# Will this change to a Trainium2 kernel pass its check?

The kernel runs 3 model parts in a row (electra, cnx2, lstm) on the 8 cores of one Trainium2 chip. It is written with Tile and Bass and kept as a source tree under src/, which a build step joins into one file. The check builds it, runs it in the instruction-level simulator with the race detector on, and compares the outputs with a reference. The source before the change passes.

## The change

~~~diff
--- a/src/common/map.py
+++ b/src/common/map.py
@@ -5,7 +5,7 @@
 def place(a):
     small = a.stack(0, constants.PLAN + cnx2.CONSTS + cnx2.SHARED + lstm.CONSTS)
     weights = a.stack(small, electra.WEIGHTS)
-    assert a.stack(small, lstm.MLP) <= weights
+    assert a.stack(small, lstm.MLP + lstm.POST_ROWS) <= weights
     kept = a.stack(weights, electra.KEPT + cnx2.MAIL + cnx2.KEPT)
     state = a.stack(kept, lstm.STATE)
     bridge = a.stack(state, electra.CONSTS + electra.BRIDGE)
--- a/src/common/stream.py
+++ b/src/common/stream.py
@@ -8,7 +8,7 @@
         self.env, self.at, self.used, self.own = env, 0, {}, 0
         self.ring = [env.tc.alloc_semaphore(f"load{i}") for i in range(RING)]
     def enter(self):
-        self.used = {}
+        self.used, self.here = {}, {}
     def issue(self, s, loads, queue=None, gate=None):
         eng, marks = queue or self.env.nc.sync, []
         if gate:
@@ -29,5 +29,9 @@
             self.start(s, self.env.nc.gpsimd, load, self.env.tc.alloc_semaphore(f"pload{self.own}"), LOADED)
     def start(self, s, eng, load, sem, count):
         eng.dma_start(out=load.dst, in_=load.src).then_inc(sem, LOADED)
+        self.here.setdefault(load.name, []).append((sem, count))
         s.done_at.setdefault((sem, count), []).append(self.env.arena[load.name][:])
+    def hold(self, engine, name):
+        for sem, count in self.here.get(name, []):
+            engine.wait_ge(sem, count)
 
--- a/src/electra/back.py
+++ b/src/electra/back.py
@@ -101,9 +101,9 @@
     a, nc = env.arena, env.nc
     with section(env, "e_back") as s:
         marks, residual = mix_out(env, s)
+        for b in range(2):
+            prepare.cols(env, s, b, (3, b))
         hid = up(env, s, marks)
-        for b in range(2):
-            prepare.cols(env, s, b, (2, b))
         prepare.diagonals(env, s, 0, 0, 7)
         prepare.fold_down(env, s, 0)
         marks, y0 = down(env, s, hid, residual)
--- a/src/electra/front.py
+++ b/src/electra/front.py
@@ -71,11 +71,11 @@
     mix = a["e_mixT"]
     with section(env, "e_attend") as s:
         pe, act, dve, pool = s.pe, s.act, s.dve, s.pool
-        mail = Mail(env, "e_mix")
+        mail = env.mix_mail = Mail(env, "e_mix")
         s.lines(mail.arrived, mail.sent)
         nc.gpsimd.memset(mix[:, 0:HALO], 0.0)
         zeros = pool(nc.gpsimd.memset(mix[:, A_AT - HALO - 2:A_AT], 0.0))
-        scored, expd, normed, turned, copied, mixed, kept = {}, {}, {}, {}, {}, {}, {}
+        scored, peaked, expd, normed, turned, copied, mixed, kept = ({} for _ in range(8))
         def scores(n):
             sc, t = a.banks[n % 2], ORDER[n]
             if n >= 2:
@@ -83,20 +83,20 @@
             for i in range(2):
                 mm = nc.tensor.matmul(sc[:, i, 0:320], lhsT=a["e_qT"][:, 128 * t:128 * t + 128], rhs=a["e_kT"][:, 320 * i:320 * i + 320], start=True, stop=True)
             scored[n] = pe(mm)
+        def peak(n):
+            pe.hold(nc.vector, scored[n])
+            peaked[n] = dve(nc.vector.tensor_reduce(out=a["e_max"][:, n:n + 1], in_=a.banks[n % 2][:, :, 0:320], axis=mybir.AxisListType.XY, op=Op.max, negate=True))
         def soften(n):
-            sc, p, t = a.banks[n % 2], a["e_p"][:, n % 2, :], ORDER[n]
-            pe.hold(nc.vector, scored[n])
-            m = dve(nc.vector.tensor_reduce(out=a["e_max"][:, t:t + 1], in_=sc[:, :, 0:320], axis=mybir.AxisListType.XY, op=Op.max, negate=True))
-            dve.hold(nc.scalar, m)
+            dve.hold(nc.scalar, peaked[n])
             if n >= 2:
                 pe.hold(nc.scalar, turned[n - 2])
-            expd[n] = act(nc.scalar.activation(p.rearrange("p (i c) -> p i c", i=2), sc[:, :, 0:320], Act.Exp, bias=a["e_max"][:, t:t + 1], accum_out=a["e_sum"][:, t:t + 1]))
+            expd[n] = act(nc.scalar.activation(a["e_p"][:, n % 2, :].rearrange("p (i c) -> p i c", i=2), a.banks[n % 2][:, :, 0:320], Act.Exp,
+                                               bias=a["e_max"][:, n:n + 1], accum_out=a["e_sum"][:, n:n + 1]))
         def normalize(n):
-            p, t = a["e_p"][:, n % 2, :], ORDER[n]
+            p, total = a["e_p"][:, n % 2, :], a["e_sum"][:, n:n + 1]
             act.hold(nc.vector, expd[n])
-            r = dve(nc.vector.reciprocal(a["e_sum"][:, t:t + 1], a["e_sum"][:, t:t + 1]))
-            dve.hold(nc.vector, r)
-            normed[n] = dve(nc.vector.tensor_scalar_mul(p, p, a["e_sum"][:, t:t + 1]))
+            dve.hold(nc.vector, dve(nc.vector.reciprocal(total, total)))
+            normed[n] = dve(nc.vector.tensor_scalar_mul(p, p, total))
         def turn(n):
             p, pt, ps = a["e_p"][:, n % 2, :], a["e_pT"][:, n % 2, :, :], a.banks[2][:, n % 2, :].bitcast(BF16)
             dve.hold(nc.tensor, normed[n])
@@ -122,15 +122,19 @@
             kept[n] = dve(nc.vector.tensor_scalar(out=mix[:, at:at + 128], in0=mx, scalar1=a["e_bv32"][:], scalar2=None, op0=Op.add))
         scores(0)
         scores(1)
+        peak(0)
         soften(0)
+        peak(1)
         for n in range(TILES + 1):
             if n + 1 < TILES:
                 soften(n + 1)
+            if n + 2 < TILES:
+                scores(n + 2)
             if n < TILES:
                 normalize(n)
                 turn(n)
             if n + 2 < TILES:
-                scores(n + 2)
+                peak(n + 2)
             if n:
                 combine(n - 1)
             if n == 3:
--- a/src/electra/loads.py
+++ b/src/electra/loads.py
@@ -23,8 +23,9 @@
            Load("e_res", res[WIN - HALO:WIN, :], x[bass.ds((pid * B_ROWS + 304) % 640, HALO), :]),
            Load("e_res", res[WIN:KEEP, :], x[bass.ds(pid * A_ROWS, A_ROWS), :])]
     up = ins["electra_w_up"].rearrange("(k p) c -> p k c", p=128)
-    down = ins["electra_w_down"].rearrange("(k p) c -> p k c", p=128)
     out += [Load("e_wup", a["e_wup"][:, :, 1024 * h:1024 * h + 1024], up[:, :, 1024 * h:1024 * h + 1024]) for h in range(2)]
-    out += [Load("e_wdown", a["e_wdown"][:, 8 * h:8 * h + 8, :], down[:, 8 * h:8 * h + 8, :]) for h in range(2)]
     return out
+def third(env):
+    a, down = env.arena, env.ins["electra_w_down"].rearrange("(k p) c -> p k c", p=128)
+    return [Load("e_wdown", a["e_wdown"][:, 8 * h:8 * h + 8, :], down[:, 8 * h:8 * h + 8, :]) for h in range(2)]
 
--- a/src/lstm/layer.py
+++ b/src/lstm/layer.py
@@ -1,14 +1,14 @@
 from src.common.lines import section
 from src.common.exchange import Mail
-from src.lstm import prepare, rows
+from src.lstm import loads, prepare, rows
 from src.lstm.config import GROUP, STEPS
 from src.lstm.post import Post
 from src.lstm.recur import Recurrence
 PLAN = {
-    4: ["0.project"], 5: ["0.share_x", "0.stats"], 6: ["0.turn"], 7: ["0.up"], 8: ["0.down", "1.project"],
-    9: ["0.share_parts", "1.share_x", "1.stats"], 10: ["0.total", "1.turn"], 11: ["0.share_out", "1.up"],
+    4: ["0.project"], 5: ["0.share_x", "0.stats"], 6: ["0.turn"], 8: ["1.project"], 9: ["1.share_x", "1.stats"], 10: ["1.turn"], 11: ["0.up"],
 }
-TAIL = ["1.down", "2.project", "1.share_parts", "2.share_x", "2.stats", "2.turn", "2.up", "1.total", "1.share_out", "2.down", "2.share_parts", "2.total", "2.share_out"]
+TAIL = ["2.project", "0.down", "2.share_x", "0.share_parts", "1.up", "2.stats", "2.turn", "1.down", "1.share_parts", "2.up", "0.total", "2.down", "2.share_parts",
+        "0.share_out", "1.total", "1.share_out", "2.total", "2.share_out"]
 SENDS = ("share_x", "share_parts", "share_out")
 def run(env):
     state = [Mail(env, f"l_h{i}") for i in range(2)]
@@ -23,6 +23,7 @@
             for p in posts:
                 p.enter(s)
             rec = Recurrence(env, s, state)
+            rec.loads = env.lstm_loads = env.lstm_loads if q else loads.mlp(env)
             for i in range(GROUP * q, GROUP * q + GROUP):
                 step(env, s, rec, posts, i)
             rec.close()
@@ -55,6 +56,9 @@
             rec.mails[(i - 1) % 2].arrived.hold(e, rec.arrived[i])
     if i:
         posts[(i - 1) // GROUP].keep(i - 1)
+        n = 4 if len(rec.loads) > 7 else 1
+        gate = (rec.mails[(i - 1) % 2].arrived, rec.arrived[i]) if i in rec.arrived else None
+        env.stream.issue(s, [rec.loads.pop(0) for _ in range(min(n, len(rec.loads)))], gate=gate)
     for name in names:
         if name.split(".")[1] in SENDS:
             stage(posts, name)
@@ -70,10 +74,10 @@
             stage(posts, name)
     if i in (0, 1, 2):
         rows.turn(env, s, i)
-    if i == 3:
+    if i == 8:
         prepare.mlp_bias(env, s)
-    if i in (4, 5, 6):
-        posts[0].mark("wmup", s.pool, prepare.mlp_gain(env, s, range(4 * (i - 4), 4 * (i - 3))))
+    if i in (8, 9, 10):
+        posts[0].mark("wmup", s.pool, prepare.mlp_gain(env, s, range(4 * (i - 8), 4 * (i - 7))))
     if i in (1, 2, 7):
         g = {1: 0, 2: 1, 7: 2}[i]
         s.act.hold(nc.gpsimd, s.act.n)
--- a/src/lstm/loads.py
+++ b/src/lstm/loads.py
@@ -10,18 +10,21 @@
     return out + [Load("l_bin", a["l_bin"][:], b_in.partition_broadcast(128))]
 def w_in(env):
     src = env.ins["lstm_w_in"].rearrange("(k p) (g u) -> p k g u", p=128, g=4)[:, :, :, bass.ds(env.pid["sp"] * UNITS, UNITS)]
-    return [Load("l_win", env.arena["l_win"][:, :, g, :], src[:, :, g, :]) for g in range(4)]
+    return [Load("l_win", env.arena["l_win"][:, 6 * h:6 * h + 6, g, :], src[:, 6 * h:6 * h + 6, g, :]) for g in range(4) for h in range(2)]
 def w_back(env):
     src = env.ins["lstm_w_back"].rearrange("(r s q) (g u) -> r g q s u", r=8, s=SLOTS, q=16, g=4)[:, :, :, :, bass.ds(env.pid["sp"] * UNITS, UNITS)]
     return [Load("l_wback", env.arena["l_wback"][16 * r:16 * r + 16, :, g, :], src[r, g]) for r in range(8) for g in range(4)]
-def mlp(env):
+def mlp_small(env):
     a, ins = env.arena, env.ins
     out = columns.loads(env, "l_stage", [ins[f"lstm_{n}"] for n in ("g_m", "b_m", "b_mup")])
     out += [Load("l_bo", a["l_bo"][:], ins["lstm_b_o"].partition_broadcast(128)), Load("l_bmd", a["l_bmd"][:], ins["lstm_b_mdown"].partition_broadcast(128))]
+    return out
+def mlp(env):
+    a, ins = env.arena, env.ins
     wo = ins["lstm_w_o"].rearrange("(r s q) c -> r q s c", r=8, s=SLOTS, q=16)
-    out += [Load("l_wo", a["l_wo"][16 * r:16 * r + 16, :, :], wo[r]) for r in range(8)]
+    out = [Load("l_wo", a["l_wo"][16 * r:16 * r + 16, :, :], wo[r]) for r in range(8)]
     up = ins["lstm_w_mup"].rearrange("(k p) c -> p k c", p=128)
-    out += [Load("l_wmup", a["l_wmup"][:, 6 * h:6 * h + 6, :], up[:, 6 * h:6 * h + 6, :]) for h in range(2)]
+    out += [Load("l_wmup", a["l_wmup"][:, 3 * h:3 * h + 3, :], up[:, 3 * h:3 * h + 3, :]) for h in range(4)]
     down = ins["lstm_w_mdown"].rearrange("(m p) c -> p m c", p=128)
-    return out + [Load("l_wmdown", a["l_wmdown"][:], down)]
+    return out + [Load("l_wmdown", a["l_wmdown"][:, m, :], down[:, m, :]) for m in range(3)]
 
--- a/src/lstm/plan.py
+++ b/src/lstm/plan.py
@@ -11,10 +11,13 @@
     ("l_if", (128, 2, 2 * V), F32), ("l_o", (128, 2, V), F32), ("l_gc", (128, 2 * V), F32), ("l_m", (128, 2 * V), F32), ("l_tc", (128, V), F32),
     ("l_h", (128, V), BF16), ("l_hs", (V, 2, 128), BF16),
 ]
+POST_ROWS = [
+    ("l_y1r", (128, 3, 768), BF16), ("l_tr", (128, SLOTS, ROWS), BF16), ("l_xall", (128, 2, 8, UNITS), BF16), ("l_nT", (128, 2, SLOTS, ROWS), BF16),
+]
 POST = [
-    ("l_y1r", (128, 3, 768), BF16), ("l_tr", (128, SLOTS, ROWS), BF16), ("l_xres", (128, 2, UNITS), F32), ("l_xo", (128, 2, UNITS), F32), ("l_xs", (128, UNITS), BF16),
-    ("l_xall", (128, 8, UNITS), BF16), ("l_stats", (128, 24), F32), ("l_mv", (128, 8), F32), ("l_nx", (128, H), BF16), ("l_nT", (128, SLOTS, ROWS), BF16),
-    ("l_hid", (128, 3, ROWS), BF16), ("l_psend", (128, H), BF16), ("l_precv", (128, 2, 8, UNITS), BF16),
+    ("l_xres", (128, 2, UNITS), F32), ("l_xo", (128, 3, UNITS), F32), ("l_xs", (128, UNITS), BF16),
+    ("l_stats", (128, 24), F32), ("l_mv", (128, 2, 8), F32), ("l_nx", (128, H), BF16),
+    ("l_hid", (128, 3, ROWS), BF16), ("l_psend", (128, H), BF16), ("l_precv", (128, 3, 8, UNITS), BF16),
     ("l_own", (128, UNITS), BF16), ("l_out", (128, 3, 8, UNITS), BF16),
 ]
 
--- a/src/lstm/post.py
+++ b/src/lstm/post.py
@@ -35,7 +35,7 @@
         self.s.done(self.s.pool, self.s.pool.n, "l_y1r", "l_bo", "l_xres")
     def project(self):
         a, nc, s, g = self.a, self.nc, self.s, self.g
-        ps, xo = s.take((2, 0))[:, 0:UNITS], a["l_xo"][:, g % 2, :]
+        ps, xo = s.take((2, 0))[:, 0:UNITS], a["l_xo"][:, g, :]
         self.hold("kept", nc.tensor)
         for c in range(SLOTS):
             mm = nc.tensor.matmul(ps, lhsT=a["l_tr"][:, c, :], rhs=a["l_wo"][:, weight_slot(c), :], start=c == 0, stop=c == SLOTS - 1)
@@ -55,33 +55,33 @@
         s.done(s.pool, s.pool.n, "l_xo", "l_xs", "l_bmd")
     def share_x(self):
         self.hold("xs", self.nc.gpsimd)
-        m = self.x_mail.send(self.env, self.a["l_xall"][:], self.a["l_xs"][:], "repeat", "R p f -> S p R f")
+        m = self.x_mail.send(self.env, self.a["l_xall"][:, self.g % 2, :, :], self.a["l_xs"][:], "repeat", "R p f -> S p R f")
         self.mark("xall", self.x_mail.arrived, m)
         self.s.done(self.x_mail.arrived, m, "l_xall")
         self.mark("x_sent", self.x_mail.sent, self.x_mail.sent.n)
         self.s.done(self.x_mail.sent, self.x_mail.sent.n, "l_xs")
     def stats(self):
         a, nc, s = self.a, self.nc, self.s
-        x = a["l_xall"][:].rearrange("p r f -> p (r f)")
+        x, mv = a["l_xall"][:, self.g % 2, :, :].rearrange("p r f -> p (r f)"), a["l_mv"][:, self.g % 2, :]
         self.hold("xall", nc.vector)
         for i in range(3):
             norm.row_chunk_stats(self.env, s, a["l_stats"][:], i, x[:, 512 * i:512 * i + 512])
-        m = norm.row_scale(self.env, s, a["l_stats"][:], 3, a["l_mv"][:], EPS, root="pool")
+        m = norm.row_scale(self.env, s, a["l_stats"][:], 3, mv, EPS, root="pool")
         self.mark("scale", s.pool, m)
         s.done(s.dve, s.dve.n, "l_xall", "l_stats", "l_mv")
         s.done(s.pool, m, "l_mv", "half")
     def turn(self):
         a, nc, s = self.a, self.nc, self.s
-        x = a["l_xall"][:].rearrange("p r f -> p (r f)")
+        x, mv = a["l_xall"][:, self.g % 2, :, :].rearrange("p r f -> p (r f)"), a["l_mv"][:, self.g % 2, :]
         self.hold("scale", nc.vector)
         for h in range(2):
-            m = norm.row_normal(self.env, s, a["l_nx"][:, 768 * h:768 * h + 768], x[:, 768 * h:768 * h + 768], a["l_mv"][:])
+            m = norm.row_normal(self.env, s, a["l_nx"][:, 768 * h:768 * h + 768], x[:, 768 * h:768 * h + 768], mv)
             s.dve.hold(nc.tensor, m)
             ps = s.take((2, h)).bitcast(BF16)
             for c in range(6):
                 mm = nc.tensor.transpose(ps[:, 128 * c:128 * c + 128], a["l_nx"][:, 768 * h + 128 * c:768 * h + 128 * c + 128], a["ident"][:])
             m = s.pe(mm)
-            out, src = a["l_nT"][:, 6 * h:6 * h + 6, :], ps[:, 0:768].rearrange("p (c r) -> p c r", c=6)
+            out, src = a["l_nT"][:, self.g % 2, 6 * h:6 * h + 6, :], ps[:, 0:768].rearrange("p (c r) -> p c r", c=6)
             if h == 0:
                 s.pe.hold(nc.scalar, m)
                 self.mark("nT0", s.act, s.act(nc.scalar.activation(out, src, Act.Copy)))
@@ -100,7 +100,7 @@
         for m in ms:
             ps = s.take((3, 0))[:, ROWS * m:ROWS * m + ROWS]
             for k in range(SLOTS):
-                mm = nc.tensor.matmul(ps, lhsT=a["l_wmup"][:, k, 128 * m:128 * m + 128], rhs=a["l_nT"][:, k, :], start=k == 0, stop=k == SLOTS - 1)
+                mm = nc.tensor.matmul(ps, lhsT=a["l_wmup"][:, k, 128 * m:128 * m + 128], rhs=a["l_nT"][:, self.g % 2, k, :], start=k == 0, stop=k == SLOTS - 1)
             s.pe.hold(nc.scalar, s.pe(mm))
             self.mark("hid", s.act, s.act(nc.scalar.activation(a["l_hid"][:, m, :], ps, Act.Relu, bias=a["l_bmup"][:, m:m + 1])))
             s.give((3, 0), s.act, s.act.n)
@@ -109,6 +109,7 @@
     def down(self, ns=range(3)):
         a, nc, s = self.a, self.nc, self.s
         self.hold("hid", nc.tensor)
+        self.env.stream.hold(nc.tensor, "l_wmdown")
         for e in (nc.scalar, nc.vector):
             self.hold_sent("p_sent", e)
         for n in ns:
@@ -132,7 +133,7 @@
     def share_parts(self):
         for n in range(3):
             self.hold(f"part{n}", self.nc.gpsimd)
-        m = self.p_mail.send(self.env, self.a["l_precv"][:, self.g % 2, :, :], self.a["l_psend"][:], "rearrange", "R p (S f) -> S p R f")
+        m = self.p_mail.send(self.env, self.a["l_precv"][:, self.g, :, :], self.a["l_psend"][:], "rearrange", "R p (S f) -> S p R f")
         self.mark("precv", self.p_mail.arrived, m)
         self.s.done(self.p_mail.arrived, m, "l_precv")
         self.mark("p_sent", self.p_mail.sent, self.p_mail.sent.n)
@@ -142,12 +143,12 @@
         ps = s.take((3, 0))[:, 0:UNITS]
         self.hold("precv", nc.tensor)
         for r in range(8):
-            mm = nc.tensor.matmul(ps, lhsT=a["ident"][:], rhs=a["l_precv"][:, g % 2, r, :], start=r == 0, stop=r == 7)
+            mm = nc.tensor.matmul(ps, lhsT=a["ident"][:], rhs=a["l_precv"][:, g, r, :], start=r == 0, stop=r == 7)
         m = s.pe(mm)
         s.pe.hold(nc.vector, m)
         self.hold("xo", nc.vector)
         self.hold_sent("o_sent", nc.vector)
-        self.mark("own", s.dve, s.dve(nc.vector.tensor_tensor(out=a["l_own"][:], in0=ps, in1=a["l_xo"][:, g % 2, :], op=Op.add)))
+        self.mark("own", s.dve, s.dve(nc.vector.tensor_tensor(out=a["l_own"][:], in0=ps, in1=a["l_xo"][:, g, :], op=Op.add)))
         s.give((3, 0), s.dve, s.dve.n)
         s.done(s.pe, m, "l_precv", "ident", a.banks[3][:])
         s.done(s.dve, s.dve.n, "l_own", "l_xo", a.banks[3][:])
--- a/src/lstm/recur.py
+++ b/src/lstm/recur.py
@@ -60,9 +60,9 @@
         dst = a["l_hT"][:, i + 1, :].rearrange("p (k f) -> p k f", k=3)
         self.arrived[i + 1] = mail.send(env, dst, hs, "repeat", "R (k q) f -> S (R q) k f", k=3, q=16)
     def close(self):
-        s, banks = self.s, [b[:] for b in self.env.arena.banks]
+        s, banks = self.s, [b[:] for b in self.env.arena.banks[0:2]]
         s.done(s.pe, s.pe.n, "l_hT", "l_wback", "l_win", "y1t", "l_bin", "part", "l_h", "ident", *banks)
-        s.done(s.act, s.act.n, "l_if", "l_o", "l_gc", "l_tc", *banks)
+        s.done(s.act, s.act.n, "l_if", "l_o", "l_gc", "l_tc", banks[0])
         s.done(s.dve, s.dve.n, "l_if", "l_o", "l_gc", "l_m", "l_tc", "l_h", "l_hs", *banks)
         for mail in self.mails:
             if mail.arrived.n:
--- a/src/schedule.py
+++ b/src/schedule.py
@@ -18,19 +18,17 @@
     exchange.hello(env)
     env.read_core_index()
     with section(env, "stream_e") as s:
-        env.stream.issue_pool(s, eloads.rows(env) + columns.loads(env, "e_stage", eloads.vectors(env)))
+        env.stream.issue_pool(s, eloads.rows(env) + columns.loads(env, "e_stage", eloads.vectors(env)) + cloads.small(env, 0) + cloads.small(env, 1))
         env.stream.issue(s, eloads.second(env))
-    with section(env, "stream_c") as s:
-        for b in range(2):
-            env.stream.issue(s, cloads.small(env, b) + cloads.weights(env, b))
-        env.stream.issue(s, lloads.initial(env) + lloads.w_in(env) + lloads.w_back(env))
     front.transpose_x(env)
     front.project(env)
     front.attend(env)
     front.columns_of(env)
+    with section(env, "stream_c") as s:
+        env.stream.issue(s, eloads.third(env) + cloads.weights(env, 0) + cloads.weights(env, 1), gate=(env.mix_mail.arrived, 0))
     back.run(env)
-    with section(env, "stream1") as s:
-        env.stream.issue(s, lloads.mlp(env))
+    with section(env, "stream_l") as s:
+        env.stream.issue(s, lloads.initial(env) + lloads.mlp_small(env) + lloads.w_in(env) + lloads.w_back(env))
     cnx2.run_block(env, 0)
     back.store(env)
     cnx2.run_block(env, 1)
~~~

## Review

The diff splits l_xall, l_nT and l_mv in src/lstm/post.py by g % 2 and reorders the group stages in src/lstm/layer.py. The single tiles l_xs, l_nx, l_hid and l_psend stay shared. Which holds in src/lstm/post.py guard l_xs when two groups overlap?

~~~text
$ cat -n src/lstm/post.py | sed -n '1,80p'
1	from concourse import bass, mybir
2	from concourse.alu_op_type import AluOpType as Op
3	from src.common import norm
4	from src.common.arena import BF16
5	from src.common.exchange import Mail
6	from src.lstm.config import BATCH, EPS, H, ROWS, SLOTS, UNITS, weight_slot
7	Act = mybir.ActivationFunctionType
8	class Post:
9	    def __init__(self, env, g, before):
10	        self.env, self.g, self.a, self.nc, self.before = env, g, env.arena, env.nc, before
11	        self.x_mail, self.p_mail, self.o_mail = (Mail(env, f"l_{n}{g}") for n in ("x", "p", "o"))
12	        self.marks, self.s = {}, None
13	    def enter(self, s):
14	        self.s, self.marks = s, {}
15	        for m in (self.x_mail, self.p_mail, self.o_mail):
16	            s.lines(m.arrived, m.sent)
17	    def mark(self, key, line, m):
18	        self.marks[key] = (line, m)
19	    def hold(self, key, engine):
20	        if key in self.marks:
21	            line, m = self.marks[key]
22	            line.hold(engine, m)
23	    def hold_sent(self, key, engine):
24	        if self.before:
25	            self.before.hold(key, engine)
26	    def keep(self, step):
27	        a, i = self.a, step % 4
28	        src = a["l_hT"][:, step + 1, :].rearrange("p (c b) -> p c b", b=BATCH)
29	        self.mark("kept", self.s.dve, self.s.dve(self.nc.vector.tensor_copy(out=a["l_tr"][:, :, BATCH * i:BATCH * i + BATCH], in_=src)))
30	        self.s.done(self.s.dve, self.s.dve.n, "l_tr", "l_hT")
31	    def residual(self):
32	        a, g = self.a, self.g
33	        src = a["l_y1r"][:, g, bass.ds(self.env.pid["pool"] % 4 * UNITS, UNITS)]
34	        self.mark("xres", self.s.pool, self.s.pool(self.nc.gpsimd.tensor_tensor(out=a["l_xres"][:, g % 2, :], in0=src, in1=a["l_bo"][:], op=Op.add)))
35	        self.s.done(self.s.pool, self.s.pool.n, "l_y1r", "l_bo", "l_xres")
36	    def project(self):
37	        a, nc, s, g = self.a, self.nc, self.s, self.g
38	        ps, xo = s.take((2, 0))[:, 0:UNITS], a["l_xo"][:, g % 2, :]
39	        self.hold("kept", nc.tensor)
40	        for c in range(SLOTS):
41	            mm = nc.tensor.matmul(ps, lhsT=a["l_tr"][:, c, :], rhs=a["l_wo"][:, weight_slot(c), :], start=c == 0, stop=c == SLOTS - 1)
42	        m = s.pe(mm)
43	        s.pe.hold(nc.vector, m)
44	        self.hold("xres", nc.vector)
45	        x = s.dve(nc.vector.tensor_tensor(out=xo, in0=ps, in1=a["l_xres"][:, g % 2, :], op=Op.add))
46	        s.give((2, 0), s.dve, x)
47	        s.dve.hold(nc.gpsimd, x)
48	        self.hold_sent("x_sent", nc.gpsimd)
49	        c = s.pool(nc.gpsimd.tensor_copy(out=a["l_xs"][:], in_=xo))
50	        self.mark("xs", s.pool, c)
51	        s.pool.hold(nc.gpsimd, c)
52	        self.mark("xo", s.pool, s.pool(nc.gpsimd.tensor_tensor(out=xo, in0=xo, in1=a["l_bmd"][:], op=Op.add)))
53	        s.done(s.pe, m, "l_tr", "l_wo", a.banks[2][:])
54	        s.done(s.dve, x, "l_xres", "l_xo", a.banks[2][:])
55	        s.done(s.pool, s.pool.n, "l_xo", "l_xs", "l_bmd")
56	    def share_x(self):
57	        self.hold("xs", self.nc.gpsimd)
58	        m = self.x_mail.send(self.env, self.a["l_xall"][:], self.a["l_xs"][:], "repeat", "R p f -> S p R f")
59	        self.mark("xall", self.x_mail.arrived, m)
60	        self.s.done(self.x_mail.arrived, m, "l_xall")
61	        self.mark("x_sent", self.x_mail.sent, self.x_mail.sent.n)
62	        self.s.done(self.x_mail.sent, self.x_mail.sent.n, "l_xs")
63	    def stats(self):
64	        a, nc, s = self.a, self.nc, self.s
65	        x = a["l_xall"][:].rearrange("p r f -> p (r f)")
66	        self.hold("xall", nc.vector)
67	        for i in range(3):
68	            norm.row_chunk_stats(self.env, s, a["l_stats"][:], i, x[:, 512 * i:512 * i + 512])
69	        m = norm.row_scale(self.env, s, a["l_stats"][:], 3, a["l_mv"][:], EPS, root="pool")
70	        self.mark("scale", s.pool, m)
71	        s.done(s.dve, s.dve.n, "l_xall", "l_stats", "l_mv")
72	        s.done(s.pool, m, "l_mv", "half")
73	    def turn(self):
74	        a, nc, s = self.a, self.nc, self.s
75	        x = a["l_xall"][:].rearrange("p r f -> p (r f)")
76	        self.hold("scale", nc.vector)
77	        for h in range(2):
78	            m = norm.row_normal(self.env, s, a["l_nx"][:, 768 * h:768 * h + 768], x[:, 768 * h:768 * h + 768], a["l_mv"][:])
79	            s.dve.hold(nc.tensor, m)
80	            ps = s.take((2, h)).bitcast(BF16)
~~~

hold_sent on the previous Post guards l_xs only if that Post has marked x_sent since its last enter, the l_hT copy into l_tr has no hold in keep, and project takes bank (2, 0). The diff moves the stages within PLAN and TAIL of src/lstm/layer.py and issues loads from step. In what order do keep, the loads, project and the other stages run there?

~~~text
$ cat -n src/lstm/layer.py | sed -n '1,80p'
1	from src.common.lines import section
2	from src.common.exchange import Mail
3	from src.lstm import prepare, rows
4	from src.lstm.config import GROUP, STEPS
5	from src.lstm.post import Post
6	from src.lstm.recur import Recurrence
7	PLAN = {
8	    4: ["0.project"], 5: ["0.share_x", "0.stats"], 6: ["0.turn"], 7: ["0.up"], 8: ["0.down", "1.project"],
9	    9: ["0.share_parts", "1.share_x", "1.stats"], 10: ["0.total", "1.turn"], 11: ["0.share_out", "1.up"],
10	}
11	TAIL = ["1.down", "2.project", "1.share_parts", "2.share_x", "2.stats", "2.turn", "2.up", "1.total", "1.share_out", "2.down", "2.share_parts", "2.total", "2.share_out"]
12	SENDS = ("share_x", "share_parts", "share_out")
13	def run(env):
14	    state = [Mail(env, f"l_h{i}") for i in range(2)]
15	    posts = [None]
16	    for g in range(3):
17	        posts.append(Post(env, g, posts[-1]))
18	    posts = posts[1:]
19	    for q in range(3):
20	        with section(env, f"lstm{q}") as s:
21	            for m in state:
22	                s.lines(m.arrived, m.sent)
23	            for p in posts:
24	                p.enter(s)
25	            rec = Recurrence(env, s, state)
26	            for i in range(GROUP * q, GROUP * q + GROUP):
27	                step(env, s, rec, posts, i)
28	            rec.close()
29	        if q == 0:
30	            rows.store(env)
31	    with section(env, "lstm_tail") as s:
32	        for p in posts:
33	            p.enter(s)
34	        posts[2].keep(STEPS - 1)
35	        for name in TAIL:
36	            stage(posts, name)
37	    for p in posts:
38	        p.store()
39	def stage(posts, name):
40	    g, what = name.split(".")
41	    getattr(posts[int(g)], what)()
42	def step(env, s, rec, posts, i):
43	    nc, names, rest = env.nc, PLAN.get(i, []), []
44	    if i == 0:
45	        first, rest = rows.gather(env, s)
46	        rec.bias(0)
47	        rec.gates_h(0, stop=False)
48	        for line, m in first:
49	            line.hold(nc.tensor, m)
50	        rec.ready = s.pe(rec.gates_x(0, stop=True))
51	    else:
52	        rec.gates_h(i)
53	    if i in rec.arrived:
54	        for e in (nc.vector, nc.gpsimd):
55	            rec.mails[(i - 1) % 2].arrived.hold(e, rec.arrived[i])
56	    if i:
57	        posts[(i - 1) // GROUP].keep(i - 1)
58	    for name in names:
59	        if name.split(".")[1] in SENDS:
60	            stage(posts, name)
61	    rec.cell(i)
62	    for line, m in rest:
63	        line.hold(nc.tensor, m)
64	    if i + 1 < STEPS:
65	        rec.bias(i + 1)
66	        rec.gates_x(i + 1)
67	    rec.share(i)
68	    for name in names:
69	        if name.split(".")[1] not in SENDS:
70	            stage(posts, name)
71	    if i in (0, 1, 2):
72	        rows.turn(env, s, i)
73	    if i == 3:
74	        prepare.mlp_bias(env, s)
75	    if i in (4, 5, 6):
76	        posts[0].mark("wmup", s.pool, prepare.mlp_gain(env, s, range(4 * (i - 4), 4 * (i - 3))))
77	    if i in (1, 2, 7):
78	        g = {1: 0, 2: 1, 7: 2}[i]
79	        s.act.hold(nc.gpsimd, s.act.n)
80	        posts[g].residual()
~~~

The order is now plain: keep, then the new load issue, then sends, cell, rest. Whether sections order tiles across their ends is not shown there. The diff changes src/common/stream.py, whose done_at feeds the section. Which waits do section, take, give and done in src/common/lines.py, imported at line 1 of layer.py, produce?

~~~text
$ cat -n src/common/lines.py | sed -n '1,80p'
1	from contextlib import contextmanager
2	class Line:
3	    def __init__(self, tc, name, step=1, fresh=False):
4	        self.sem, self.step, self.n, self.name = tc.alloc_semaphore(name, fresh=fresh), step, 0, name
5	    def __call__(self, inst):
6	        inst.then_inc(self.sem, self.step)
7	        self.n += self.step
8	        return self.n
9	    def hold(self, engine, mark):
10	        engine.wait_ge(self.sem, mark)
11	class Section:
12	    def __init__(self, env, done):
13	        self.env, self.done_at = env, done
14	        self.pe, self.act, self.dve, self.pool = env.lines
15	        self.used = list(env.lines)
16	        self.credit = {}
17	    def give(self, bank, line, mark):
18	        self.credit[bank] = (line, mark)
19	    def take(self, bank):
20	        if bank in self.credit:
21	            line, mark = self.credit[bank]
22	            line.hold(self.env.nc.tensor, mark)
23	        return self.env.arena.banks[bank[0]][:, bank[1], :]
24	    def lines(self, *more):
25	        for line in more:
26	            line.n = 0
27	            self.used.append(line)
28	        return more if len(more) > 1 else more[0]
29	    def done(self, line, mark, *names):
30	        whole = [self.env.arena[n][:] if isinstance(n, str) else self.env.arena.pair_of(n) for n in names]
31	        self.done_at.setdefault((line.sem, mark), []).extend(whole)
32	@contextmanager
33	def section(env, name):
34	    for line in env.lines:
35	        line.n = 0
36	    env.stream.enter()
37	    done = {}
38	    with env.tc.tile_critical(name=name, done=done):
39	        sec = Section(env, done)
40	        yield sec
41	        for line in sec.used:
42	            if line.n:
43	                done.setdefault((line.sem, line.n), [])
~~~

Each section resets the line counts and passes a done map to tile_critical; take holds a bank only after a give of the same section. The diff issues loads from inside the step and adds here and hold in src/common/stream.py. How does issue use the ring, its queue, its gate and done_at in one section?

~~~text
$ cat -n src/common/stream.py | sed -n '1,40p'
1	RING = 12
2	LOADED = 16
3	class Load:
4	    def __init__(self, name, dst, src):
5	        self.name, self.dst, self.src = name, dst, src
6	class Stream:
7	    def __init__(self, env):
8	        self.env, self.at, self.used, self.own = env, 0, {}, 0
9	        self.ring = [env.tc.alloc_semaphore(f"load{i}") for i in range(RING)]
10	    def enter(self):
11	        self.used = {}
12	    def issue(self, s, loads, queue=None, gate=None):
13	        eng, marks = queue or self.env.nc.sync, []
14	        if gate:
15	            gate[0].hold(eng, gate[1])
16	        for load in loads:
17	            slot = self.at % RING
18	            self.at += 1
19	            sem, n = self.ring[slot], self.used.get(slot, 0)
20	            if n:
21	                eng.wait_ge(sem, LOADED * n)
22	            self.start(s, eng, load, sem, LOADED * (n + 1))
23	            self.used[slot] = n + 1
24	            marks.append((sem, LOADED * (n + 1)))
25	        return marks
26	    def issue_pool(self, s, loads):
27	        for load in loads:
28	            self.own += 1
29	            self.start(s, self.env.nc.gpsimd, load, self.env.tc.alloc_semaphore(f"pload{self.own}"), LOADED)
30	    def start(self, s, eng, load, sem, count):
31	        eng.dma_start(out=load.dst, in_=load.src).then_inc(sem, LOADED)
32	        s.done_at.setdefault((sem, count), []).append(self.env.arena[load.name][:])
~~~

The ring waits on earlier counts of the same section, and every load enters its tile in done_at of the section that issues it. The diff moves l_y1r, l_tr, l_xall and l_nT into POST_ROWS, beside MLP in src/common/map.py. Which tiles does each stack of the map place, and what shares the weights region?

~~~text
$ grep -rnE 'a\.stack\(|(F32|BF16)\),|PLACES|def place|return' src/common/map.py
5:def place(a):
6:    small = a.stack(0, constants.PLAN + cnx2.CONSTS + cnx2.SHARED + lstm.CONSTS)
7:    weights = a.stack(small, electra.WEIGHTS)
8:    assert a.stack(small, lstm.MLP) <= weights
9:    kept = a.stack(weights, electra.KEPT + cnx2.MAIL + cnx2.KEPT)
10:    state = a.stack(kept, lstm.STATE)
11:    bridge = a.stack(state, electra.CONSTS + electra.BRIDGE)
12:    work = max(a.stack(bridge, electra.FRONT), a.stack(bridge, electra.BACK), a.stack(state, cnx2.WORK))
13:    cweights = a.stack(work, cnx2.WEIGHTS)
14:    assert a.stack(work, lstm.POST) <= cweights
15:    end = a.stack(cweights, lstm.RECUR)
~~~

The map listing above covers the stack calls of src/common/map.py. The tile shapes lie in the plan lists that the diff edits, such as POST in src/lstm/plan.py. Which tiles do the plan lists in src hold?

~~~text
$ grep -rnE '(F32|BF16)\),|^(WEIGHTS|KEPT|CONSTS|SHARED|MLP|STATE|POST|BRIDGE|MAIL|STEP|PLAN|[A-Z_]+) = \[' src
src/electra/plan.py:3:WEIGHTS = [
src/electra/plan.py:4:    ("e_wqk", (128, 4, 128), BF16), ("e_wv", (128, 4, 64), BF16), ("e_wo", (64, HEADS, D), BF16),
src/electra/plan.py:5:    ("e_wup", (128, 4, 2048), BF16), ("e_wdown", (128, 16, D), BF16),
src/electra/plan.py:6:    ("e_brow", (128, 2048), BF16),
src/electra/plan.py:8:CONSTS = [
src/electra/plan.py:9:    ("e_bqk", (128, 1), BF16), ("e_bqk32", (128, 1), F32), ("e_bv", (64, 1), BF16), ("e_bv32", (64, 1), F32),
src/electra/plan.py:10:    ("e_vec", (KEEP, 6, D), BF16),
src/electra/plan.py:11:    ("e_res", (KEEP, D), BF16), ("e_stage", (16, 128), BF16), ("col_a", (128, 16), F32),
src/electra/plan.py:13:BRIDGE = [
src/electra/plan.py:14:    ("e_mixT", (64, 648), BF16), ("e_mixR", (64, HEADS, KEEP), BF16), ("e_x1", (KEEP, D), F32), ("e_bias", (KEEP, D), F32), ("e_mv", (KEEP, 8), F32),
src/electra/plan.py:16:FRONT = [
src/electra/plan.py:17:    ("e_x", (128, 5, D), BF16), ("e_xT", (128, 4, 640), BF16), ("e_qT", (64, 640), BF16), ("e_kT", (64, 640), BF16),
src/electra/plan.py:18:    ("e_v", (128, 5, E), BF16), ("e_p", (128, 2, 640), BF16), ("e_pT", (128, 2, 5, 128), BF16), ("e_max", (128, 8), F32), ("e_sum", (128, 8), F32),
src/electra/plan.py:20:BACK = [
src/electra/plan.py:21:    ("e_t", (KEEP, D), F32), ("e_stats", (KEEP, 24), F32), ("e_nx", (KEEP, D), BF16),
src/electra/plan.py:22:    ("e_nT", (128, 4, KEEP), BF16), ("e_hid", (128, 16, KEEP), BF16),
src/electra/plan.py:24:KEPT = [("e_y0", (KEEP, D), BF16), ("e_y0all", (KEEP, HEADS, D), BF16)]
src/cnx2/plan.py:3:WEIGHTS = [(f"c_{n}{b}", s, BF16) for b in range(2) for n, s in (
src/cnx2/plan.py:5:CONSTS = [(f"c_{n}{b}", s, d) for b in range(2) for n, s, d in (
src/cnx2/plan.py:6:    ("stage", (COLS, 128), BF16), ("col", (128, COLS), F32), ("colb", (128, COLS), BF16), ("bup", (128, MT), F32), ("lsb", (128, KT), F32))]
src/cnx2/plan.py:7:SHARED = [("c_xb", (128, KT, WIN), BF16)]
src/cnx2/plan.py:8:WORK = [
src/cnx2/plan.py:9:    ("c_x", (128, KT, WIN), F32), ("c_u", (128, KT, OWN), BF16), ("c_sq", (128, KT, OWN), BF16), ("c_c", (128, KT, OWN), F32),
src/cnx2/plan.py:10:    ("c_mean", (128, OWN), F32), ("c_std", (128, OWN), F32), ("c_rstd", (128, OWN), F32),
src/cnx2/plan.py:11:    ("c_h", (128, 2, HK * OWN), BF16), ("c_hid", (128, MT, POS), BF16), ("c_junk", (128, MT, POS), BF16),
src/cnx2/plan.py:12:    ("c_ssq", (128, 4), F32), ("c_size", (128, 3), F32), ("c_sizes", (128, 8, 3), F32), ("c_gs", (128, 4), F32), ("c_den", (128, 4), F32),
src/cnx2/plan.py:13:    ("c_scale", (128, 4), F32), ("c_junk2", (128, 24), F32),
src/cnx2/plan.py:14:    ("c_send", (128, 2, 8, HK * WIN), BF16), ("c_recv", (128, 2, 8, HK * WIN), BF16),
src/cnx2/plan.py:16:MAIL = [("c_hall", (128, 2, 8, HK * OWN), BF16)]
src/cnx2/plan.py:17:KEPT = [("c_y1", (128, 2, HK * OWN), BF16), ("y1all", (128, 2, 8, HK * OWN), BF16), ("y1t", (128, KT, POS), BF16)]
src/common/constants.py:4:PLAN = [
src/common/constants.py:5:    ("ident", (128, 128), BF16), ("ones", (128, 128), BF16), ("mean32", (128, 128), F32), ("part", (128, 32), BF16),
src/common/constants.py:6:    ("half", (128, 4), F32), ("eps5", (128, 1), F32), ("eps6", (128, 1), F32), ("edge", (128, 2), F32), ("edges", (128, 9), F32), ("warm", (1, 32), F32), ("hello", (1, 8), F32),
src/lstm/layer.py:11:TAIL = ["1.down", "2.project", "1.share_parts", "2.share_x", "2.stats", "2.turn", "2.up", "1.total", "1.share_out", "2.down", "2.share_parts", "2.total", "2.share_out"]
src/lstm/plan.py:3:RECUR = [("l_win", (128, SLOTS, 4, UNITS), BF16), ("l_wback", (128, SLOTS, 4, UNITS), BF16)]
src/lstm/plan.py:4:MLP = [("l_wmup", (128, SLOTS, MID), BF16), ("l_wmdown", (128, 3, H), BF16), ("l_wo", (128, SLOTS, UNITS), BF16)]
src/lstm/plan.py:5:CONSTS = [
src/lstm/plan.py:6:    ("l_bin", (128, 4, UNITS), BF16), ("l_bo", (128, UNITS), BF16), ("l_bmd", (128, UNITS), BF16), ("l_stage", (27, 128), BF16),
src/lstm/plan.py:7:    ("l_col", (128, 27), F32), ("l_colb", (128, 27), BF16), ("l_bmup", (128, 3), F32),
src/lstm/plan.py:9:STATE = [
(49 lines in all)
~~~

The map places POST_ROWS after MLP at the start of the e_wqk to e_brow region and POST at work, over cnx2.WEIGHTS; sizes of HEADS, D and UNITS stay unread. The close hunk drops banks 2 and 3 from done. Do up, down, share_parts and total in src/lstm/post.py hold l_hid, l_nT, l_psend and both banks themselves?

~~~text
$ cat -n src/lstm/post.py | sed -n '80,159p'
80	            ps = s.take((2, h)).bitcast(BF16)
81	            for c in range(6):
82	                mm = nc.tensor.transpose(ps[:, 128 * c:128 * c + 128], a["l_nx"][:, 768 * h + 128 * c:768 * h + 128 * c + 128], a["ident"][:])
83	            m = s.pe(mm)
84	            out, src = a["l_nT"][:, 6 * h:6 * h + 6, :], ps[:, 0:768].rearrange("p (c r) -> p c r", c=6)
85	            if h == 0:
86	                s.pe.hold(nc.scalar, m)
87	                self.mark("nT0", s.act, s.act(nc.scalar.activation(out, src, Act.Copy)))
88	                s.give((2, 0), s.act, s.act.n)
89	            else:
90	                s.pe.hold(nc.vector, m)
91	                self.mark("nT1", s.dve, s.dve(nc.vector.tensor_copy(out=out, in_=src)))
92	                s.give((2, 1), s.dve, s.dve.n)
93	        s.done(s.pe, s.pe.n, "l_nx", "ident", a.banks[2][:])
94	        s.done(s.act, s.act.n, "l_nT", a.banks[2][:])
95	        s.done(s.dve, s.dve.n, "l_nT", "l_nx", "l_mv", "l_xall", a.banks[2][:])
96	    def up(self, ms=range(3)):
97	        a, nc, s = self.a, self.nc, self.s
98	        for key in ("nT0", "nT1", "wmup"):
99	            self.hold(key, nc.tensor)
100	        for m in ms:
101	            ps = s.take((3, 0))[:, ROWS * m:ROWS * m + ROWS]
102	            for k in range(SLOTS):
103	                mm = nc.tensor.matmul(ps, lhsT=a["l_wmup"][:, k, 128 * m:128 * m + 128], rhs=a["l_nT"][:, k, :], start=k == 0, stop=k == SLOTS - 1)
104	            s.pe.hold(nc.scalar, s.pe(mm))
105	            self.mark("hid", s.act, s.act(nc.scalar.activation(a["l_hid"][:, m, :], ps, Act.Relu, bias=a["l_bmup"][:, m:m + 1])))
106	            s.give((3, 0), s.act, s.act.n)
107	        s.done(s.pe, s.pe.n, "l_nT", "l_wmup", a.banks[3][:])
108	        s.done(s.act, s.act.n, "l_hid", "l_bmup", a.banks[3][:])
109	    def down(self, ns=range(3)):
110	        a, nc, s = self.a, self.nc, self.s
111	        self.hold("hid", nc.tensor)
112	        for e in (nc.scalar, nc.vector):
113	            self.hold_sent("p_sent", e)
114	        for n in ns:
115	            bank = ((3, 1), (2, 0), (2, 1))[n]
116	            ps = s.take(bank)
117	            for m in range(3):
118	                mm = nc.tensor.matmul(ps, lhsT=a["l_hid"][:, m, :], rhs=a["l_wmdown"][:, m, 512 * n:512 * n + 512], start=m == 0, stop=m == 2)
119	            m = s.pe(mm)
120	            out = a["l_psend"][:, 512 * n:512 * n + 512]
121	            if n == 1:
122	                s.pe.hold(nc.scalar, m)
123	                self.mark(f"part{n}", s.act, s.act(nc.scalar.activation(out, ps, Act.Copy)))
124	                s.give(bank, s.act, s.act.n)
125	            else:
126	                s.pe.hold(nc.vector, m)
127	                self.mark(f"part{n}", s.dve, s.dve(nc.vector.tensor_copy(out=out, in_=ps)))
128	                s.give(bank, s.dve, s.dve.n)
129	        s.done(s.pe, s.pe.n, "l_hid", "l_wmdown", a.banks[2][:], a.banks[3][:])
130	        s.done(s.act, s.act.n, "l_psend", a.banks[2][:])
131	        s.done(s.dve, s.dve.n, "l_psend", a.banks[2][:], a.banks[3][:])
132	    def share_parts(self):
133	        for n in range(3):
134	            self.hold(f"part{n}", self.nc.gpsimd)
135	        m = self.p_mail.send(self.env, self.a["l_precv"][:, self.g % 2, :, :], self.a["l_psend"][:], "rearrange", "R p (S f) -> S p R f")
136	        self.mark("precv", self.p_mail.arrived, m)
137	        self.s.done(self.p_mail.arrived, m, "l_precv")
138	        self.mark("p_sent", self.p_mail.sent, self.p_mail.sent.n)
139	        self.s.done(self.p_mail.sent, self.p_mail.sent.n, "l_psend")
140	    def total(self):
141	        a, nc, s, g = self.a, self.nc, self.s, self.g
142	        ps = s.take((3, 0))[:, 0:UNITS]
143	        self.hold("precv", nc.tensor)
144	        for r in range(8):
145	            mm = nc.tensor.matmul(ps, lhsT=a["ident"][:], rhs=a["l_precv"][:, g % 2, r, :], start=r == 0, stop=r == 7)
146	        m = s.pe(mm)
147	        s.pe.hold(nc.vector, m)
148	        self.hold("xo", nc.vector)
149	        self.hold_sent("o_sent", nc.vector)
150	        self.mark("own", s.dve, s.dve(nc.vector.tensor_tensor(out=a["l_own"][:], in0=ps, in1=a["l_xo"][:, g % 2, :], op=Op.add)))
151	        s.give((3, 0), s.dve, s.dve.n)
152	        s.done(s.pe, m, "l_precv", "ident", a.banks[3][:])
153	        s.done(s.dve, s.dve.n, "l_own", "l_xo", a.banks[3][:])
154	    def share_out(self):
155	        self.hold("own", self.nc.gpsimd)
156	        m = self.o_mail.send(self.env, self.a["l_out"][:, self.g, :, :], self.a["l_own"][:], "repeat", "R p f -> S p R f")
157	        self.s.done(self.o_mail.arrived, m, "l_out")
158	        self.mark("o_sent", self.o_mail.sent, self.o_mail.sent.n)
159	        self.s.done(self.o_mail.sent, self.o_mail.sent.n, "l_own")
~~~

On printed lines of src/lstm/post.py, l_hid is ordered by the PE count that ACT waits on, l_psend by p_sent in the tail, and posts release banks 2 and 3. The diff puts prepare.mlp_bias and mlp_gain both at step 8, in lstm2, where steps 3 and 4 lay in two sections. Does src/lstm/prepare.py order them there?

~~~text
$ cat -n src/lstm/prepare.py | sed -n '1,60p'
1	from src.common import columns, fold
2	from src.common.arena import BF16
3	from src.lstm.config import BATCH, CT, SLOTS, V, weight_slot
4	def initial(env, s, bank, free):
5	    nc, a = env.nc, env.arena
6	    free[0].hold(nc.tensor, free[1])
7	    ps, h0 = bank.bitcast(BF16), a["l_h0p"][:].rearrange("b (s c) -> b s c", s=SLOTS)
8	    m = s.pool(nc.gpsimd.tensor_copy(out=h0.rearrange("b s (r q) -> b s r q", r=8), in_=a["l_h0"][:].rearrange("b (r s q) -> b s r q", r=8, q=16)))
9	    s.done(s.pool, m, "l_h0", "l_h0p")
10	    s.pool.hold(nc.tensor, m)
11	    for c in range(SLOTS):
12	        mm = nc.tensor.transpose(ps[:, BATCH * c:BATCH * c + BATCH], h0[:, weight_slot(c), :], a["ident"][0:BATCH, 0:BATCH])
13	    m = s.pe(mm)
14	    s.pe.hold(nc.vector, m)
15	    s.dve(nc.vector.tensor_copy(out=a["l_hT"][:, 0, :], in_=ps[:, 0:SLOTS * BATCH]))
16	    last = s.dve(nc.vector.tensor_copy(out=a["l_gc"][:, V:2 * V], in_=a["l_c0"][:]))
17	    s.done(s.pe, m, "l_h0p", "ident", bank)
18	    s.done(s.dve, last, "l_hT", "l_gc", "l_c0", bank)
19	    return last
20	def mlp_bias(env, s):
21	    nc, a, col = env.nc, env.arena, env.arena["l_col"]
22	    bank = s.take((3, 1))
23	    m = columns.turn(env, s, "l_stage", 27, bank, "l_col", "l_colb")
24	    s.dve.hold(nc.tensor, m)
25	    s.dve.hold(nc.vector, m)
26	    m = fold.bias(env, s, a["l_wmup"], SLOTS, 3, a["l_colb"][:, 12:24], col[:, 24:27], a["l_bmup"][:], bank)
27	    s.give((3, 1), s.dve, m)
28	    s.done(s.pe, s.pe.n, "l_stage", "ident", "l_wmup", "l_colb", bank)
29	    s.done(s.dve, m, "l_bmup", "l_col", "l_colb", bank)
30	    s.dve.hold(nc.gpsimd, m)
31	def mlp_gain(env, s, ks):
32	    m = fold.gain(env, s, env.arena["l_wmup"], env.arena["l_col"], ks, s.pool)
33	    s.done(s.pool, m, "l_wmup", "l_col")
34	    return m
~~~

The order stands: mlp_bias ends with a gpsimd hold on its last DVE mark, so mlp_gain follows it at step 8. Still open: the gate with count 0 on mix_mail.arrived in stream_c, and waits on h arrival from the sync queue. What do the docs say of waits, done and semaphore counts inside tile_critical?

~~~text
$ grep -rnE 'tile_critical|fresh|done=|wait_ge|alloc_semaphore' docs
(library or docs, not printed)
~~~

The grep pointed to docs/trainium-docs/programming-models/02-tile.md lines 118 to 173, where listed semaphores get their entry count added to the waits of the body; 46 lines matched. Does a wait with count 0 in stream_c count from the entry, and what orders accesses that a done list leaves out, such as banks 2 and 3 in close?

~~~text
$ cat -n docs/trainium-docs/programming-models/02-tile.md | sed -n '116,175p'
(library or docs, not printed)
~~~

That page says that, in a section with done=, waits of the body on listed semaphores get their entry counts added, that values in done must be true, and that the kernel itself has to order instructions within the body. From the close hunk in src/lstm/recur.py: which banks do PE, ACT and DVE touch in the recurrence?

~~~text
$ cat -n src/lstm/recur.py | sed -n '1,72p'
1	from concourse import mybir
2	from concourse.alu_op_type import AluOpType as Op
3	from src.common.arena import BF16
4	from src.lstm.config import BATCH, CT, SLOTS, V, weight_slot
5	Act = mybir.ActivationFunctionType
6	G = 4 * V
7	class Recurrence:
8	    def __init__(self, env, s, mails):
9	        self.env, self.s, self.mails = env, s, mails
10	        self.read, self.arrived, self.copied, self.updated, self.tanhed = {}, {}, {}, {}, {}
11	    def bank(self, i):
12	        return self.env.arena.banks[0][:, i % 2, 0:G]
13	    def gates(self, i, lhs, w, slots, start=False, stop=False):
14	        ps = self.bank(i)
15	        for c in range(slots):
16	            for j in range(CT):
17	                mm = self.env.nc.tensor.matmul(ps[BATCH * j:BATCH * j + BATCH, :].rearrange("p (g v) -> p g v", g=4), lhsT=lhs(c),
18	                                               rhs=w(c)[:, :, V * j:V * j + V], start=start and c == 0, stop=stop and c == slots - 1)
19	        return mm
20	    def bias(self, i):
21	        a = self.env.arena
22	        if i - 2 in self.read:
23	            self.s.act.hold(self.env.nc.tensor, self.read[i - 2])
24	        return self.gates(i, lambda c: a["part"][:], lambda c: a["l_bin"][:], 1, start=True)
25	    def gates_x(self, i, stop=False):
26	        a = self.env.arena
27	        return self.gates(i, lambda c: a["y1t"][:, c % 6, BATCH * i:BATCH * i + BATCH], lambda c: a["l_win"][:, c, :, :], SLOTS, stop=stop)
28	    def gates_h(self, i, stop=True):
29	        a, nc = self.env.arena, self.env.nc
30	        if i in self.arrived:
31	            self.mails[(i - 1) % 2].arrived.hold(nc.tensor, self.arrived[i])
32	        mm = self.gates(i, lambda c: a["l_hT"][:, i, BATCH * c:BATCH * c + BATCH], lambda c: a["l_wback"][:, weight_slot(c), :, :], SLOTS, stop=stop)
33	        self.ready = self.s.pe(mm) if stop else None
34	    def cell(self, i):
35	        env, s, nc, a = self.env, self.s, self.env.nc, self.env.arena
36	        ps, gc, m2 = self.bank(i), a["l_gc"], a["l_m"]
37	        iff, o = a["l_if"][:, i % 2, :], a["l_o"][:, i % 2, :]
38	        s.pe.hold(nc.scalar, self.ready)
39	        s.act(nc.scalar.activation(gc[:, 0:V], ps[:, 2 * V:3 * V], Act.Tanh))
40	        m = s.act(nc.scalar.activation(iff, ps[:, 0:2 * V], Act.Sigmoid))
41	        s.act.hold(nc.vector, m)
42	        p = s.dve(nc.vector.tensor_tensor(out=m2[:], in0=iff, in1=gc[:], op=Op.mult))
43	        self.read[i] = s.act(nc.scalar.activation(o, ps[:, 3 * V:4 * V], Act.Sigmoid))
44	        s.dve.hold(nc.vector, p)
45	        u = s.dve(nc.vector.tensor_tensor(out=gc[:, V:2 * V], in0=m2[:, 0:V], in1=m2[:, V:2 * V], op=Op.add))
46	        s.dve.hold(nc.scalar, u)
47	        t = s.act(nc.scalar.activation(a["l_tc"][:], gc[:, V:2 * V], Act.Tanh))
48	        s.act.hold(nc.vector, t)
49	        self.updated[i] = s.dve(nc.vector.tensor_tensor(out=a["l_h"][:], in0=o, in1=a["l_tc"][:], op=Op.mult))
50	    def share(self, i):
51	        env, s, nc, a = self.env, self.s, self.env.nc, self.env.arena
52	        pt, hs, mail = a.banks[1][0:V, i % 2, :].bitcast(BF16)[:, 0:128], a["l_hs"][:, i % 2, :], self.mails[i % 2]
53	        s.dve.hold(nc.tensor, self.updated[i])
54	        m = s.pe(nc.tensor.transpose(pt, a["l_h"][:], a["ident"][:]))
55	        s.pe.hold(nc.vector, m)
56	        if i - 2 in self.copied:
57	            mail.sent.hold(nc.vector, mail.sent.n)
58	        self.copied[i] = s.dve(nc.vector.tensor_copy(out=hs, in_=pt))
59	        s.dve.hold(nc.gpsimd, self.copied[i])
60	        dst = a["l_hT"][:, i + 1, :].rearrange("p (k f) -> p k f", k=3)
61	        self.arrived[i + 1] = mail.send(env, dst, hs, "repeat", "R (k q) f -> S (R q) k f", k=3, q=16)
62	    def close(self):
63	        s, banks = self.s, [b[:] for b in self.env.arena.banks]
64	        s.done(s.pe, s.pe.n, "l_hT", "l_wback", "l_win", "y1t", "l_bin", "part", "l_h", "ident", *banks)
65	        s.done(s.act, s.act.n, "l_if", "l_o", "l_gc", "l_tc", *banks)
66	        s.done(s.dve, s.dve.n, "l_if", "l_o", "l_gc", "l_m", "l_tc", "l_h", "l_hs", *banks)
67	        for mail in self.mails:
68	            if mail.arrived.n:
69	                s.done(mail.arrived, mail.arrived.n, "l_hT")
70	                s.done(mail.sent, mail.sent.n, "l_hs")
~~~

In src/lstm/recur.py PE touches banks 0 and 1, ACT bank 0 and DVE bank 1, so close as changed lists what the recurrence uses, and bank 0 for DVE besides. Left are, among others, these hunks: cols taking (3, b) before up, e_wdown loaded later, and cnx2 small loads moved to the gpsimd queue. Which lines take or give banks, use e_wdown, or slice by an engine's core index?

~~~text
$ grep -rnE 'pid\[|def small|e_wdown|take\(|give\(|def cols' src
src/electra/plan.py:5:    ("e_wup", (128, 4, 2048), BF16), ("e_wdown", (128, 16, D), BF16),
src/electra/loads.py:19:    a, ins, pid = env.arena, env.ins, env.pid["sp"]
src/electra/loads.py:28:    out += [Load("e_wdown", a["e_wdown"][:, 8 * h:8 * h + 8, :], down[:, 8 * h:8 * h + 8, :]) for h in range(2)]
src/electra/back.py:79:            mm = nc.tensor.matmul(ps, lhsT=a["e_hid"][:, k, :], rhs=a["e_wdown"][:, k, HALF * half:HALF * half + HALF], start=k == 0, stop=k == 15)
src/electra/back.py:117:        s.done(s.pe, s.pe.n, "e_mixR", "e_wo", "e_nx", "e_wup", "e_brow", "e_nT", "e_hid", "e_wdown", "ident", "ones", *[b[:] for b in a.banks])
src/cnx2/prepare.py:5:def cols(env, s, b, bank):
src/cnx2/prepare.py:7:    held, bank = bank, s.take(bank)
src/cnx2/prepare.py:11:    s.give(held, s.dve, m)
src/cnx2/loads.py:3:def small(env, b):
src/common/lines.py:17:    def give(self, bank, line, mark):
src/common/lines.py:19:    def take(self, bank):
src/common/constants.py:24:    m = s.pool(env.nc.gpsimd.tensor_copy(out=env.arena["edge"][:], in_=env.arena["edges"][:, bass.ds(env.pid["pool"], 2)]))
src/lstm/rows.py:22:    ps = s.take((2, t % 2)).bitcast(BF16)
src/lstm/rows.py:28:    s.give((2, t % 2), s.act, c)
src/lstm/prepare.py:22:    bank = s.take((3, 1))
src/lstm/prepare.py:27:    s.give((3, 1), s.dve, m)
src/lstm/post.py:33:        src = a["l_y1r"][:, g, bass.ds(self.env.pid["pool"] % 4 * UNITS, UNITS)]
src/lstm/post.py:38:        ps, xo = s.take((2, 0))[:, 0:UNITS], a["l_xo"][:, g % 2, :]
src/lstm/post.py:46:        s.give((2, 0), s.dve, x)
src/lstm/post.py:80:            ps = s.take((2, h)).bitcast(BF16)
src/lstm/post.py:88:                s.give((2, 0), s.act, s.act.n)
src/lstm/post.py:92:                s.give((2, 1), s.dve, s.dve.n)
src/lstm/post.py:101:            ps = s.take((3, 0))[:, ROWS * m:ROWS * m + ROWS]
src/lstm/post.py:106:            s.give((3, 0), s.act, s.act.n)
src/lstm/post.py:116:            ps = s.take(bank)
src/lstm/post.py:124:                s.give(bank, s.act, s.act.n)
src/lstm/post.py:128:                s.give(bank, s.dve, s.dve.n)
src/lstm/post.py:142:        ps = s.take((3, 0))[:, 0:UNITS]
src/lstm/post.py:151:        s.give((3, 0), s.dve, s.dve.n)
src/lstm/loads.py:6:    a, ins, u0 = env.arena, env.ins, env.pid["sp"] * UNITS
src/lstm/loads.py:12:    src = env.ins["lstm_w_in"].rearrange("(k p) (g u) -> p k g u", p=128, g=4)[:, :, :, bass.ds(env.pid["sp"] * UNITS, UNITS)]
src/lstm/loads.py:15:    src = env.ins["lstm_w_back"].rearrange("(r s q) (g u) -> r g q s u", r=8, s=SLOTS, q=16, g=4)[:, :, :, :, bass.ds(env.pid["sp"] * UNITS, UNITS)]
~~~

The grep shows no core index in src/cnx2/loads.py, so its small loads need no sync register. src/electra/back.py line 79 uses e_wdown, inside the back stage. back.py never calls take, so whether its raw banks spare (3, b) was not shown and stays open. Does the changed kernel pass the check?

## Verdict

1. The diff postpones stages, streams the MLP weights from step, moves loads, and reorders electra work. 2. l_nT: 0.up at step 11 now follows 1.turn at step 10. Post.turn and Post.up both use g % 2, so the slots differ; 2.turn reuses slot 0 one section after 0.up. 3. l_xall uses the same index in share_x, stats and turn. l_xo and l_precv get a slot per group. 4. l_psend is guarded by p_sent (post.py 112-113), l_own by o_sent (149). l_hid: ACT waits for a later PE count (104), so the previous down has read it. 5. 15 loads are issued as 4, 4, then one each at steps 3 to 9: l_wo in lstm0, l_wmup by step 6, l_wmdown by step 9. Their readers stand in later sections, ordered through done_at. 6. mlp_bias and mlp_gain now share lstm2; lstm/prepare.py line 30 makes gpsimd wait for the bias. 7. close: recur.py lines 12 and 52 use banks 0 and 1, ACT bank 0; the Post stages list banks 2 and 3. 8. Whether the gate of 0 gets an entry count in stream_c, whose done map leaves out mix_mail.arrived, stays open. 9. Open: bank (3, b) in e_back against raw users in back.py, which weighs most; the number of pload semaphores; the size of e_wo in the map; done in rows.turn. The new bank was likely chosen to be free, so a pass is likely.

Forecast: passes.

## The check

~~~text
tile_stack_electra_cnx2_lstm.py: 35 modules, 1454 lines
Relative error of output 0 in the simulator: 4.167e-03
Relative error of output 1 in the simulator: 5.289e-03
Relative error of output 2 in the simulator: 6.185e-03
1 passed
~~~

## What the pass rests on

The check printed 1 passed, with relative errors of 4.167e-03, 5.289e-03 and 6.185e-03. The changed PLAN puts 1.turn at step 10 ahead of 0.up at step 11, and the two slots of l_nT keep those groups apart. What does the check report if turn and up use slot 0 for every group?

The second slot of l_nT guards the normalized rows of group 0 until 0.up reads them at step 11, after 1.turn wrote at step 10. With one slot, 1.turn overwrites them, so 0.up multiplies the rows of group 1. No race should arise: before 0.up, PE waits in share(11) for the DVE product, which follows the DVE copy of 1.turn and, through the ACT mark of tanh, its ACT copy. In the tail, 2.turn copies only after PE transposes that follow 1.up. Group 0 should then end with wrong values.

~~~diff
--- a/src/lstm/post.py
+++ b/src/lstm/post.py
@@ -81,7 +81,7 @@
             for c in range(6):
                 mm = nc.tensor.transpose(ps[:, 128 * c:128 * c + 128], a["l_nx"][:, 768 * h + 128 * c:768 * h + 128 * c + 128], a["ident"][:])
             m = s.pe(mm)
-            out, src = a["l_nT"][:, self.g % 2, 6 * h:6 * h + 6, :], ps[:, 0:768].rearrange("p (c r) -> p c r", c=6)
+            out, src = a["l_nT"][:, 0, 6 * h:6 * h + 6, :], ps[:, 0:768].rearrange("p (c r) -> p c r", c=6)
             if h == 0:
                 s.pe.hold(nc.scalar, m)
                 self.mark("nT0", s.act, s.act(nc.scalar.activation(out, src, Act.Copy)))
@@ -100,7 +100,7 @@
         for m in ms:
             ps = s.take((3, 0))[:, ROWS * m:ROWS * m + ROWS]
             for k in range(SLOTS):
-                mm = nc.tensor.matmul(ps, lhsT=a["l_wmup"][:, k, 128 * m:128 * m + 128], rhs=a["l_nT"][:, self.g % 2, k, :], start=k == 0, stop=k == SLOTS - 1)
+                mm = nc.tensor.matmul(ps, lhsT=a["l_wmup"][:, k, 128 * m:128 * m + 128], rhs=a["l_nT"][:, 0, k, :], start=k == 0, stop=k == SLOTS - 1)
             s.pe.hold(nc.scalar, s.pe(mm))
             self.mark("hid", s.act, s.act(nc.scalar.activation(a["l_hid"][:, m, :], ps, Act.Relu, bias=a["l_bmup"][:, m:m + 1])))
             s.give((3, 0), s.act, s.act.n)
~~~

Wrong values are likely: the build and the simulator run should finish without a race message, and the comparison should fail on an output that holds the LSTM rows, because group 0 gets the MLP term of group 1.

~~~text
tile_stack_electra_cnx2_lstm.py: 35 modules, 1454 lines
Relative error of output 0 in the simulator: 4.167e-03
Relative error of output 1 in the simulator: 5.289e-03
Relative error of output 2 in the simulator: 2.806e-01
E   AssertionError: relative error 2.805945e-01 > 2e-2 in output 2
E   assert 0.28059454513189824 < 0.02
1 failed
~~~

## Why

In the changed src/lstm/layer.py, 1.turn stands at step 10 and 0.up at step 11, so the normalized rows of group 0 are still needed when group 1 writes its own. In src/lstm/post.py, turn and up index l_nT by g % 2, which keeps the two groups in separate slots. With slot 0 for every group, 1.turn writes over the rows of group 0; that run printed no race message and failed on output 2, at 2.806e-01 against 2e-2. The runs do not isolate the other parts of the change, such as bank (3, b) in e_back or the gate on mix_mail.arrived. One l_nT slot held in the source before the change, where 0.up preceded 1.turn; two slots held where 0.up followed, and one slot in that later order gave wrong values.

Read before the verdict: src/lstm/post.py:1-80, src/lstm/layer.py:1-80, src/common/lines.py:1-80, src/common/stream.py:1-40, src/lstm/post.py:80-159, src/lstm/prepare.py:1-60, docs/trainium-docs/programming-models/02-tile.md:116-175, src/lstm/recur.py:1-72.
